# Will this change to a Trainium2 kernel pass its check?

The kernel runs 3 model parts in a row (w2v, aftf, olmo1) on the 8 cores of one Trainium2 chip. It is written with Tile and Bass and kept as a source tree under src/, which a build step joins into one file. The check builds it, runs it in the instruction-level simulator with the race detector on, and compares the outputs with a reference. The source before the change passes.

## The change

~~~diff
--- a/src/w2v/attend.py
+++ b/src/w2v/attend.py
@@ -8,26 +8,26 @@
 from src.w2v.qkv import Heads, Projection
 ENTER = [
     *(("C", 0), ("X", 0), ("N", 0, "p"), ("W", 0), ("C", 1), ("X", 1), ("N", 1, "a"), ("C", 2), ("X", 2), ("T", 0), ("C", 3), ("N", 2, "p"), ("X", 3)),
-    *(("T", 1), ("C", 4), ("B", 0, 2), ("W", 1), ("X", 4), ("Q", 0, 0, 0), ("N", 3, "p"), ("C", 5), ("Q", 0, 0, 1), ("K", 0, 0, 0), ("N", 4, "d")),
-    *(("K", 0, 0, 1), ("C", 6), ("T", 2), ("X", 5, 6), ("T", 3), ("W", 2), ("B", 2, 3), ("C", 7), ("V", 0, 0, 0), ("V", 0, 0, 1), ("T", 4), ("N", 5, "p")),
-    *(("N", 6, "d"), ("C", 8), ("L", 8), ("A",), ("X", 7, 8), ("Q", 0, 1, 0), ("C", 9), ("X", 9), ("Q", 0, 1, 1), ("N", 7, "p"), ("T", 6), ("K", 0, 1, 0)),
-    *(("K", 0, 1, 1), ("N", 9, "d"), ("T", 5), ("N", 8, "p"), ("T", 7)),
+    *(("T", 1), ("C", 4), ("W", 1), ("X", 4), ("T", 2), ("B", 0, 2), ("Q", 0, 0, 0), ("N", 3, "p"), ("C", 5), ("Q", 0, 0, 1), ("K", 0, 0, 0), ("N", 4, "d")),
+    *(("K", 0, 0, 1), ("C", 6), ("X", 5, 6), ("T", 3), ("T", 4), ("W", 2), ("B", 2, 3), ("C", 7), ("V", 0, 0, 0), ("V", 0, 0, 1), ("N", 5, "p"), ("N", 6, "d")),
+    *(("Q", 0, 1, 0), ("Q", 0, 1, 1), ("C", 8), ("L", 8), ("A",), ("X", 7, 8), ("K", 0, 1, 0), ("N", 7, "p"), ("K", 0, 1, 1), ("C", 9), ("X", 9), ("T", 6)),
+    *(("N", 9, "d"), ("T", 5), ("N", 8, "p")),
 ]
+M = ("M",)
 PROJECT = [
-    *(("M",), ("M",), ("V", 0, 1, 0), ("M",), ("M",), ("T", 8), ("M",), ("Q", 1, 0, 0), ("M",), ("M",), ("Q", 1, 0, 1), ("M",), ("M",), ("K", 1, 0, 0)),
-    *(("R", 0, 0), ("M",), ("M",), ("K", 1, 0, 1), ("E", 0, 0, 0), ("M",), ("M",), ("V", 0, 1, 1), ("M",), ("M",), ("T", 9), ("L", 2), ("E", 0, 0, 1)),
-    *(("M",), ("M",), ("V", 1, 0, 0), ("M",), ("M",), ("E", 0, 0, 2), ("Q", 1, 1, 0), ("M",), ("E", 0, 0, 3), ("Q", 1, 1, 1), ("K", 1, 1, 0), ("R", 0, 1)),
-    *(("E", 0, 0, 4), ("K", 1, 1, 1), ("V", 1, 0, 1)),
+    *(M, M, ("T", 7), M, M, ("T", 8), M, M, ("T", 9), ("L", 2), M, M, ("Q", 1, 0, 0), ("R", 0, 0), M, ("Q", 1, 0, 1), M, ("Z", 0, 0), M, ("K", 1, 0, 0), M),
+    *(("E", 0, 0, 0), M, ("K", 1, 0, 1), M, ("E", 0, 0, 1), M, ("V", 0, 1, 0), M, ("E", 0, 0, 2), M, ("V", 0, 1, 1), M, ("E", 0, 0, 3), M, ("Q", 1, 1, 0), M),
+    *(("Q", 1, 1, 1), ("R", 0, 1), ("E", 0, 0, 4), ("K", 1, 1, 0), ("Z", 0, 1), ("K", 1, 1, 1)),
 ]
 MIX_FIRST = [
-    *(("M",), ("M",), ("S", 0, 0), ("E", 0, 1, 0), ("M",), ("M",), ("M",), ("M",), ("S", 0, 1), ("E", 0, 1, 1), ("M",), ("M",), ("M",), ("M",)),
-    *(("V", 1, 1, 0), ("E", 0, 1, 2), ("F", 0, 0), ("M",), ("M",), ("V", 1, 1, 1), ("E", 0, 1, 3), ("F", 0, 1), ("R", 1, 0), ("M",), ("M",)),
-    *(("M",), ("M",), ("E", 0, 1, 4), ("M",), ("M",), ("S", 0, 2), ("E", 1, 0, 0), ("M",), ("M",)),
+    *(("E", 0, 1, 0), ("V", 1, 0, 0), M, M, ("V", 1, 0, 1), ("E", 0, 1, 1), M, M, ("S", 0, 0), M, M, ("E", 0, 1, 2), M, M, ("F", 0, 0), ("S", 0, 1), M, M),
+    *(("E", 0, 1, 3), M, M, ("R", 1, 0), ("V", 1, 1, 0), M, M, ("E", 0, 1, 4), ("Z", 1, 0), M, ("F", 0, 1), M, ("V", 1, 1, 1), M, M, ("S", 0, 2), ("E", 1, 0, 0)),
+    *(M, M),
 ]
 MIX_SECOND = [
-    *(("R", 1, 1), ("F", 0, 2), ("S", 0, 3), ("E", 1, 0, 1), ("F", 0, 3), ("S", 0, 4), ("E", 1, 0, 2), ("E", 1, 0, 3), ("F", 0, 4), ("E", 1, 0, 4)),
-    *(("E", 1, 1, 0), ("E", 1, 1, 1), ("S", 1, 0), ("E", 1, 1, 2), ("S", 1, 1), ("E", 1, 1, 3), ("F", 1, 0), ("S", 1, 2), ("E", 1, 1, 4), ("F", 1, 1)),
-    *(("F", 1, 2), ("S", 1, 3), ("S", 1, 4), ("F", 1, 3), ("F", 1, 4)),
+    *(("E", 1, 0, 1), ("R", 1, 1), ("S", 0, 3), ("E", 1, 0, 2), ("Z", 1, 1), ("F", 0, 2), ("S", 0, 4), ("F", 0, 3), ("E", 1, 0, 3), ("F", 0, 4)),
+    *(("E", 1, 0, 4), ("E", 1, 1, 0), ("E", 1, 1, 1), ("S", 1, 0), ("E", 1, 1, 2), ("S", 1, 1), ("F", 1, 0), ("E", 1, 1, 3), ("S", 1, 2), ("F", 1, 1)),
+    *(("E", 1, 1, 4), ("F", 1, 2), ("S", 1, 3), ("S", 1, 4), ("F", 1, 3), ("F", 1, 4)),
 ]
 def attend(env, more_loads, own):
     tables.switch(env, tables.LOGEXP)
@@ -57,7 +57,8 @@
         "K": lambda *at: proj.queries_or_keys(1, *at),
         "V": proj.values,
         "M": maxima.step,
-        "R": maxima.rows,
+        "R": maxima.turn,
+        "Z": maxima.place,
         "E": mixing.exponentials,
         "S": mixing.sums,
         "F": mixing.turn,
@@ -67,6 +68,7 @@
             steps[kind](*at)
     follow(ENTER)
     follow(PROJECT)
+    proj.last_bank()
     maxima.more_banks()
     follow(MIX_FIRST)
     mixing.more_banks()
--- a/src/w2v/maxima.py
+++ b/src/w2v/maxima.py
@@ -2,27 +2,28 @@
 from src.w2v.config import CHUNKS, E, HALF, HEADS, SEG, SEG_TILES, SEGS
 class Maxima:
     def __init__(self, env, space, heads):
-        self.env, self.heads = env, heads
+        self.env, self.heads, self.turned = env, heads, {}
         self.part = [space.tile([P, SEG_TILES, HEADS, 2], F32, f"max_part{s}") for s in range(SEGS)]
         self.minus = space.tile([P, SEG_TILES, P], BF16, "max_minus")
         self.ps = env.arena.banks((6, 7), [P, HALF], F32, "max_ps")
         env.nc.gpsimd.memset(self.minus[:], 0.0)
         self.units = [(s, i, c, h) for s in range(SEGS) for i in range(SEG_TILES) for c in range(2) for h in range(HEADS)]
     def more_banks(self):
-        self.ps = self.env.arena.banks((2, 3, 6, 7), [P, HALF], F32, "max_ps")
+        self.ps = self.env.arena.banks((6, 7, 2), [P, HALF], F32, "max_ps")
     def step(self):
         nc, (s, i, c, h) = self.env.nc, self.units.pop(0)
         ps, row, col = self.ps(), s * SEG + i * P, s * SEG + c * HALF
         nc.tensor.matmul(ps[:], self.heads.q[:, h, row : row + P], self.heads.k[:, h, col : col + HALF], start=True, stop=True)
         nc.vector.tensor_reduce(self.part[s][:, i, 1 - h, c : c + 1], ps[:], axis=AX.X, op=ALU.max)
-    def rows(self, s, c):
+    def turn(self, s, c):
         nc, (first, last) = self.env.nc, CHUNKS[s][c]
         nc.vector.tensor_reduce(self.minus[:, first:last, ::E], self.part[s][:, first:last], axis=AX.X, op=ALU.max, negate=True)
-        ps = self.env.arena.bank(5, [P, last - first, P], BF16, "max_turn")
+        ps = self.turned[s, c] = self.env.arena.bank(5, [P, last - first, P], BF16, "max_turn")
         for i in range(first, last):
             nc.tensor.transpose(ps[:, i - first, :], self.minus[:, i, :], self.env.consts.identity[:])
-        flat, cols = ps[:].rearrange("p t c -> p (t c)"), slice(s * SEG + first * P, s * SEG + last * P)
-        for h, copy in enumerate((nc.scalar.copy, nc.vector.tensor_copy)):
+    def place(self, s, c):
+        (first, last), flat = CHUNKS[s][c], self.turned.pop((s, c))[:].rearrange("p t c -> p (t c)")
+        for h in range(HEADS):
             o = self.heads.other(h)
-            copy(self.heads.q[o, h, cols], flat[o, :])
+            self.env.nc.vector.tensor_copy(self.heads.q[o, h, s * SEG + first * P : s * SEG + last * P], flat[o, :])
 
--- a/src/w2v/qkv.py
+++ b/src/w2v/qkv.py
@@ -1,7 +1,7 @@
 from src.common.base import ACT, ALU, BANK, BF16, F32, KT, P
 from src.common.stream import fetch, row_runs
 from src.w2v.config import CHUNKS, E, HEADS, SEG_TILES, TILES, TOKENS
-HOW = {(0, 0, 0): "act", (0, 0, 1): "pool", (0, 1, 0): "pool", (0, 1, 1): "pool", (1, 0, 0): "act", (1, 0, 1): "dve", (1, 1, 0): "act", (1, 1, 1): "dve"}
+HOW = {(0, 0, 0): "act", (0, 0, 1): "pool", (0, 1, 0): "pool", (0, 1, 1): "pool", (1, 0, 0): "act", (1, 0, 1): "act", (1, 1, 0): "act", (1, 1, 1): "dve"}
 class Heads:
     def __init__(self, env, space):
         nc = env.nc
@@ -40,6 +40,8 @@
         fetch(env, sems(), self.rows, biases, env.nc.scalar)
     def load(self, j, sem):
         fetch(self.env, sem, self.raw[j], [(self.raw[j][:], row_runs(self.env.ins[f"w2v_w_{'qkv'[j]}"]))])
+    def last_bank(self):
+        self.vps = self.env.arena.banks((3,), [P, BANK // P, P], F32, "v_ps")
     def gained(self, j):
         g = self.gain[:].unsqueeze(2).broadcast_to([P, KT, P])
         self.env.nc.gpsimd.tensor_tensor(self.w[j][:], self.raw[j][:], g, ALU.mult)
@@ -75,11 +77,12 @@
             nc.gpsimd.tensor_copy(dst[own(1), 1, cols], dst[own(1), 0, cols])
             nc.gpsimd.memset(dst[self.heads.extra(0), 0, cols], 0.0)
             return
-        nc.scalar.activation(dst[own(0), 0, cols], ps[own(0), :n], ACT.Identity, bias=bias[own(0), :])
-        if how == "act":
-            nc.scalar.activation(dst[own(1), 1, cols], ps[own(1), :n], ACT.Identity, bias=bias[own(1), :])
-        else:
-            nc.vector.tensor_scalar(dst[own(1), 1, cols], ps[own(1), :n], bias[own(1), :], None, ALU.add)
+        for h in range(HEADS):
+            to, src, b = dst[own(h), h, cols], ps[own(h), :n], bias[own(h), :]
+            if how == "act":
+                nc.scalar.activation(to, src, ACT.Identity, bias=b)
+            else:
+                nc.vector.tensor_scalar(to, src, b, None, ALU.add)
     def values(self, s, c, half):
         nc, heads = self.env.nc, self.heads
         first, last = (s * SEG_TILES + t for t in CHUNKS[s][c])
~~~

## Review

The diff reorders the step lists in attend.py, splits the row step in maxima.py and moves PSUM banks. What does attend.py look like before the change, and in what order are the steps issued?

~~~text
$ cat -n src/w2v/attend.py | sed -n '1,80p'
1	from src.common import tables
2	from src.common.base import BF16, CORES, P
3	from src.common.warm import warm
4	from src.w2v.config import OWN
5	from src.w2v.entry import Entry
6	from src.w2v.maxima import Maxima
7	from src.w2v.mixing import Mixing
8	from src.w2v.qkv import Heads, Projection
9	ENTER = [
10	    *(("C", 0), ("X", 0), ("N", 0, "p"), ("W", 0), ("C", 1), ("X", 1), ("N", 1, "a"), ("C", 2), ("X", 2), ("T", 0), ("C", 3), ("N", 2, "p"), ("X", 3)),
11	    *(("T", 1), ("C", 4), ("B", 0, 2), ("W", 1), ("X", 4), ("Q", 0, 0, 0), ("N", 3, "p"), ("C", 5), ("Q", 0, 0, 1), ("K", 0, 0, 0), ("N", 4, "d")),
12	    *(("K", 0, 0, 1), ("C", 6), ("T", 2), ("X", 5, 6), ("T", 3), ("W", 2), ("B", 2, 3), ("C", 7), ("V", 0, 0, 0), ("V", 0, 0, 1), ("T", 4), ("N", 5, "p")),
13	    *(("N", 6, "d"), ("C", 8), ("L", 8), ("A",), ("X", 7, 8), ("Q", 0, 1, 0), ("C", 9), ("X", 9), ("Q", 0, 1, 1), ("N", 7, "p"), ("T", 6), ("K", 0, 1, 0)),
14	    *(("K", 0, 1, 1), ("N", 9, "d"), ("T", 5), ("N", 8, "p"), ("T", 7)),
15	]
16	PROJECT = [
17	    *(("M",), ("M",), ("V", 0, 1, 0), ("M",), ("M",), ("T", 8), ("M",), ("Q", 1, 0, 0), ("M",), ("M",), ("Q", 1, 0, 1), ("M",), ("M",), ("K", 1, 0, 0)),
18	    *(("R", 0, 0), ("M",), ("M",), ("K", 1, 0, 1), ("E", 0, 0, 0), ("M",), ("M",), ("V", 0, 1, 1), ("M",), ("M",), ("T", 9), ("L", 2), ("E", 0, 0, 1)),
19	    *(("M",), ("M",), ("V", 1, 0, 0), ("M",), ("M",), ("E", 0, 0, 2), ("Q", 1, 1, 0), ("M",), ("E", 0, 0, 3), ("Q", 1, 1, 1), ("K", 1, 1, 0), ("R", 0, 1)),
20	    *(("E", 0, 0, 4), ("K", 1, 1, 1), ("V", 1, 0, 1)),
21	]
22	MIX_FIRST = [
23	    *(("M",), ("M",), ("S", 0, 0), ("E", 0, 1, 0), ("M",), ("M",), ("M",), ("M",), ("S", 0, 1), ("E", 0, 1, 1), ("M",), ("M",), ("M",), ("M",)),
24	    *(("V", 1, 1, 0), ("E", 0, 1, 2), ("F", 0, 0), ("M",), ("M",), ("V", 1, 1, 1), ("E", 0, 1, 3), ("F", 0, 1), ("R", 1, 0), ("M",), ("M",)),
25	    *(("M",), ("M",), ("E", 0, 1, 4), ("M",), ("M",), ("S", 0, 2), ("E", 1, 0, 0), ("M",), ("M",)),
26	]
27	MIX_SECOND = [
28	    *(("R", 1, 1), ("F", 0, 2), ("S", 0, 3), ("E", 1, 0, 1), ("F", 0, 3), ("S", 0, 4), ("E", 1, 0, 2), ("E", 1, 0, 3), ("F", 0, 4), ("E", 1, 0, 4)),
29	    *(("E", 1, 1, 0), ("E", 1, 1, 1), ("S", 1, 0), ("E", 1, 1, 2), ("S", 1, 1), ("E", 1, 1, 3), ("F", 1, 0), ("S", 1, 2), ("E", 1, 1, 4), ("F", 1, 1)),
30	    *(("F", 1, 2), ("S", 1, 3), ("S", 1, 4), ("F", 1, 3), ("F", 1, 4)),
31	]
32	def attend(env, more_loads, own):
33	    tables.switch(env, tables.LOGEXP)
34	    work, ring = env.arena.space("work"), env.arena.space("ring", skip=env.arena.base_of_slot(8))
35	    entry = Entry(env, ring)
36	    warm(env, 7, 9.0)
37	    heads = Heads(env, work)
38	    proj = Projection(env, ring, entry.h, heads)
39	    sems = [env.stream.lend() for _ in range(14)]
40	    for kind in "xxxqxxkxvxx":
41	        entry.load(sems.pop()) if kind == "x" else proj.load("qkv".index(kind), sems.pop())
42	    proj.load_vectors(sems.pop)
43	    mix = work.tile([P, CORES, OWN], BF16, "mix")
44	    maxima = Maxima(env, work, heads)
45	    mixing = Mixing(env, work, ring, heads, proj.bias[:, 2:3], mix)
46	    norms = dict(d=env.nc.vector, p=env.nc.gpsimd, a=env.nc.scalar)
47	    steps = {
48	        "C": entry.statistics,
49	        "X": entry.columns_of,
50	        "N": lambda t, e: entry.norm(t, norms[e]),
51	        "A": more_loads,
52	        "W": proj.gained,
53	        "B": proj.biases,
54	        "L": lambda n: env.stream.more(n, entry.stats.last),
55	        "T": entry.turn,
56	        "Q": lambda *at: proj.queries_or_keys(0, *at),
57	        "K": lambda *at: proj.queries_or_keys(1, *at),
58	        "V": proj.values,
59	        "M": maxima.step,
60	        "R": maxima.rows,
61	        "E": mixing.exponentials,
62	        "S": mixing.sums,
63	        "F": mixing.turn,
64	    }
65	    def follow(names):
66	        for kind, *at in names:
67	            steps[kind](*at)
68	    follow(ENTER)
69	    follow(PROJECT)
70	    maxima.more_banks()
71	    follow(MIX_FIRST)
72	    mixing.more_banks()
73	    follow(MIX_SECOND)
74	    env.links.scatter([(own[:], mix[:])], "R p S a -> S p R a")
~~~

The diff adds last_bank and changes the copies out of PSUM there. Which banks, buffers and engines do the projection steps use before the change?

~~~text
$ cat -n src/w2v/qkv.py | sed -n '1,80p'
1	from src.common.base import ACT, ALU, BANK, BF16, F32, KT, P
2	from src.common.stream import fetch, row_runs
3	from src.w2v.config import CHUNKS, E, HEADS, SEG_TILES, TILES, TOKENS
4	HOW = {(0, 0, 0): "act", (0, 0, 1): "pool", (0, 1, 0): "pool", (0, 1, 1): "pool", (1, 0, 0): "act", (1, 0, 1): "dve", (1, 1, 0): "act", (1, 1, 1): "dve"}
5	class Heads:
6	    def __init__(self, env, space):
7	        nc = env.nc
8	        self.q = space.tile([P, HEADS, TOKENS], BF16, "q_heads")
9	        self.k = space.tile([P, HEADS, TOKENS], BF16, "k_heads")
10	        self.v = space.tile([P, TILES, HEADS, E + 1], BF16, "v_heads")
11	        for h in range(HEADS):
12	            nc.vector.memset(self.q[self.other(h), h, :], 0.0)
13	            nc.vector.memset(self.k[self.other(h), h, :], 0.0)
14	            nc.gpsimd.memset(self.k[self.extra(h), h, :], 1.0)
15	        nc.vector.memset(self.v[:, :, :, E : E + 1], 1.0)
16	    @staticmethod
17	    def own(h):
18	        return slice(E * h, E * h + E)
19	    @staticmethod
20	    def other(h):
21	        return slice(E * (1 - h), E * (1 - h) + E)
22	    @staticmethod
23	    def extra(h):
24	        return slice(E * (1 - h), E * (1 - h) + 1)
25	class Projection:
26	    def __init__(self, env, space, h, heads):
27	        self.env, self.h, self.heads, self.open = env, h, heads, {}
28	        self.raw, self.w = ([space.tile([P, KT, P], BF16, f"qkv_{n}{j}") for j in range(3)] for n in ("raw", "gained"))
29	        self.bias = env.hold.tile([P, 3], F32, "qkv_bias")
30	        self.ps = env.arena.banks((2, 3), [P, BANK], F32, "qk_ps")
31	        self.vps = env.arena.banks((4,), [P, BANK // P, P], F32, "v_ps")
32	    def load_vectors(self, sems):
33	        env = self.env
34	        self.gain, self.shift = (env.hold.tile([P, KT], BF16, f"norm_{n}") for n in "gb")
35	        self.rows = env.hold.tile([3, P], BF16, "qkv_bias_rows")
36	        order = "(p k) -> p k"
37	        for tile, name in ((self.gain, "w2v_g_a"), (self.shift, "w2v_b_a")):
38	            fetch(env, sems(), tile, [(tile[:], env.ins[name][:].rearrange(order, p=P))], env.nc.scalar)
39	        biases = [(self.rows[j : j + 1, :], env.ins[f"w2v_b_{n}"][:].unsqueeze(0)) for j, n in enumerate("qkv")]
40	        fetch(env, sems(), self.rows, biases, env.nc.scalar)
41	    def load(self, j, sem):
42	        fetch(self.env, sem, self.raw[j], [(self.raw[j][:], row_runs(self.env.ins[f"w2v_w_{'qkv'[j]}"]))])
43	    def gained(self, j):
44	        g = self.gain[:].unsqueeze(2).broadcast_to([P, KT, P])
45	        self.env.nc.gpsimd.tensor_tensor(self.w[j][:], self.raw[j][:], g, ALU.mult)
46	    def biases(self, first, last):
47	        env, nc, shift = self.env, self.env.nc, self.shift
48	        if first == 0:
49	            self.own = env.hold.tile([P, 3], F32, "qkv_own_bias")
50	            turned = env.arena.bank(5, [P, 4], BF16, "bias_turn")
51	            nc.tensor.transpose(turned[:, 0:3], self.rows[:], env.consts.identity[0:3, 0:3])
52	            nc.vector.tensor_copy(self.own[:], turned[:, 0:3])
53	        ps = env.arena.bank(6, [P, 3], F32, "bias_ps")
54	        for j in range(first, last):
55	            for k in range(KT):
56	                nc.tensor.matmul(ps[:, j : j + 1], self.raw[j][:, k, :], shift[:, k : k + 1], start=k == 0, stop=k == KT - 1)
57	        nc.vector.tensor_tensor(self.bias[:, first:last], ps[:, first:last], self.own[:, first:last], ALU.add)
58	    def _half(self, key, half, new):
59	        if half == 0:
60	            self.open[key] = new()
61	        return self.open[key], range(half * KT // 2, (half + 1) * KT // 2)
62	    def queries_or_keys(self, j, s, c, half):
63	        nc, heads = self.env.nc, self.heads
64	        ps, ks = self._half((j, s, c), half, self.ps)
65	        first, last = (s * SEG_TILES + t for t in CHUNKS[s][c])
66	        at, n, dst = first * P, (last - first) * P, (heads.q, heads.k)[j]
67	        for k in ks:
68	            nc.tensor.matmul(ps[:, :n], self.w[j][:, k, :], self.h[:, k, at : at + n], start=k == 0, stop=k == KT - 1)
69	        if half:
70	            self._spread(dst, ps, slice(at, at + n), n, self.bias[:, j : j + 1], HOW[j, s, c])
71	    def _spread(self, dst, ps, cols, n, bias, how):
72	        nc, own = self.env.nc, self.heads.own
73	        if how == "pool":
74	            nc.scalar.activation(dst[:, 0, cols], ps[:, :n], ACT.Identity, bias=bias)
75	            nc.gpsimd.tensor_copy(dst[own(1), 1, cols], dst[own(1), 0, cols])
76	            nc.gpsimd.memset(dst[self.heads.extra(0), 0, cols], 0.0)
77	            return
78	        nc.scalar.activation(dst[own(0), 0, cols], ps[own(0), :n], ACT.Identity, bias=bias[own(0), :])
79	        if how == "act":
80	            nc.scalar.activation(dst[own(1), 1, cols], ps[own(1), :n], ACT.Identity, bias=bias[own(1), :])
~~~

The change calls arena.banks with other bank numbers and arena.bank still with 5. Where in src are these two defined and which call sites name which banks?

~~~text
$ grep -rnE 'arena|def banks?\b' src
src/olmo1/plan.py:14:        self.space = self.env.arena.space("work")
src/olmo1/finish.py:12:    ps = env.arena.bank(4 + t, [P, OUT], F32, "share_ps")
src/olmo1/glu.py:9:        self.sides = [[env.arena.bank(2 * side + i, [P, TOKENS], F32, f"glu_ps{side}{i}") for i in range(2)] for side in range(2)]
src/olmo1/glu.py:64:        return [self.env.arena.bank(4 * (1 - t) + c, [P, BANK], F32, "down_ps") for c in range(WIDTH // BANK)]
src/schedule.py:3:from src.common.arena import SIDE, SLOTS, Arena
src/schedule.py:17:    env.arena = Arena(stack, tc)
src/schedule.py:18:    env.hold = env.arena.space("hold")
src/schedule.py:22:    env.stream = Stream(env, env.arena.space("ring").turns(SLOTS, [P, SLOT], BF16, "slot"))
src/schedule.py:29:            side = env.arena.space("lands", skip=SIDE)
src/common/norm.py:39:        self.stat = lambda what: env.arena.bank(bank, [P, self.n], F32, f"{name}_{what}")
src/common/norm.py:72:    ps = env.arena.bank(bank, [P, tiles], F32, f"{name}_ps")
src/common/warm.py:5:    ps = env.arena.bank(bank, [P, BANK], F32, "warm_ps")
src/common/arena.py:14:        self.sbuf = stack.enter_context(tc.sbuf_pool(name="arena", bufs=1))
src/common/arena.py:27:    def bank(self, number, shape, dtype, name):
src/common/arena.py:30:    def banks(self, numbers, shape, dtype, name):
src/common/arena.py:39:    def __init__(self, arena, zone, at, end):
src/common/arena.py:40:        self.arena, self.zone, self.at, self.end = arena, zone, at, end
src/common/arena.py:47:        return self.arena.sbuf.tile(shape, dtype, name=name, offset=self._take(shape, dtype))
src/common/arena.py:50:        return Turns(lambda i: self.arena.sbuf.tile(shape, dtype, name=name, offset=places[i % n]))
src/common/arena.py:55:        return Space(self.arena, self.zone, at, self.at)
src/common/arena.py:57:        return Space(self.arena, self.zone, self.at, self.end)
src/common/stream.py:1:from src.common.arena import SLOTS
src/common/mlp.py:21:        self.ups = [env.arena.bank(b, [P, n], F32, f"{name}_up{b}") for b in banks]
src/common/lands.py:6:        space = env.arena.space("lands")
src/common/lands.py:14:        nc, space = env.nc, env.arena.space("lands")
src/common/lands.py:25:        space = env.arena.space("lands")
src/common/project.py:6:        self.held = [env.arena.bank(b, [P, self.per, n], F32, f"{name}{i}") for i, b in enumerate(numbers)]
src/common/rows.py:4:    ps = env.arena.bank(bank, [tokens, KT, P], BF16, f"{name}_ps")
src/common/rows.py:12:    ps = env.arena.bank(bank, [P, KT, tokens], BF16, f"{name}_ps")
src/common/columns.py:21:        ps = env.arena.bank(bank, [P, total], BF16, f"turn_{group}")
src/common/env.py:9:    arena: Any = None
src/aftf/near.py:22:            ps = self.env.arena.bank(3 + r % 2, [P, TILES, P], BF16, "near_turn")
src/aftf/mlp.py:9:        work = env.arena.space("work")
src/aftf/mlp.py:11:        self.ups = [env.arena.bank(i, [P, TOKENS], F32, f"aftf_up_ps{i}") for i in range(HID_TILES)]
src/aftf/mlp.py:33:        banks = [env.arena.bank(b, [P, TOKENS], F32, f"aftf_down_ps{b}") for b in (4, 5, 6)]
src/aftf/mlp.py:54:        nc, ps, first = self.env.nc, self.env.arena.bank(4, [P, 2, KT // 2 * OWN], F32, "aftf_sum_ps"), None
src/aftf/features.py:19:        ps = self.env.arena.bank(bank, [P, TOKENS], F32, f"aftf_proj{j}")
src/aftf/features.py:41:        ps = self.env.arena.bank(bank, [P, TILES, P], BF16, f"{name}_turn")
src/aftf/features.py:52:        acc = self.env.arena.bank(bank, [P, TOKENS], F32, f"{name}_ps")
src/build.py:3:The modules import each other as usual, by full path: "from src.common.arena import place", "from src.common import arena".
(56 lines in all)
~~~

The grep puts bank and banks at src/common/arena.py:27 and :30; its list was cut at 40 of 56, so the w2v call sites are not complete. How do bank and banks place a tile, and does a new tile on a bank replace the older one?

~~~text
$ cat -n src/common/arena.py | sed -n '1,75p'
1	from math import prod
2	from concourse import mybir
3	from src.common.base import KIB
4	SLOT_BYTES = 8 * KIB
5	SLOTS = 17
6	ZONES = dict(hold=11 * KIB, lands=24 * KIB + 512, work=36 * KIB, ring=SLOTS * SLOT_BYTES)
7	SIDE = 12 * KIB
8	LIMIT = 207 * KIB + 768
9	ALIGN = 32
10	BANK_BYTES = 2 * KIB
11	class Arena:
12	    def __init__(self, stack, tc):
13	        assert sum(ZONES.values()) <= LIMIT, sum(ZONES.values())
14	        self.sbuf = stack.enter_context(tc.sbuf_pool(name="arena", bufs=1))
15	        self.psum = stack.enter_context(tc.psum_pool(name="banks", bufs=1))
16	        self.base, at = {}, 0
17	        for name, size in ZONES.items():
18	            self.base[name] = at
19	            at += size
20	    @staticmethod
21	    def base_of_slot(n):
22	        return n * SLOT_BYTES
23	    def space(self, zone, skip=0, size=None):
24	        end = self.base[zone] + (ZONES[zone] if size is None else skip + size)
25	        assert end <= self.base[zone] + ZONES[zone]
26	        return Space(self, zone, self.base[zone] + skip, end)
27	    def bank(self, number, shape, dtype, name):
28	        assert number * BANK_BYTES + prod(shape[1:]) * mybir.dt.size(dtype) <= 8 * BANK_BYTES
29	        return self.psum.tile(shape, dtype, name=name, offset=number * BANK_BYTES)
30	    def banks(self, numbers, shape, dtype, name):
31	        return Turns(lambda i: self.bank(numbers[i % len(numbers)], shape, dtype, name))
32	class Turns:
33	    def __init__(self, make):
34	        self.make, self.count = make, 0
35	    def __call__(self):
36	        self.count += 1
37	        return self.make(self.count - 1)
38	class Space:
39	    def __init__(self, arena, zone, at, end):
40	        self.arena, self.zone, self.at, self.end = arena, zone, at, end
41	    def _take(self, shape, dtype):
42	        at, size = self.at, prod(shape[1:]) * mybir.dt.size(dtype)
43	        self.at += -(-size // ALIGN) * ALIGN
44	        assert self.at <= self.end, f"{self.zone}: {self.at - self.end} bytes too many"
45	        return at
46	    def tile(self, shape, dtype, name):
47	        return self.arena.sbuf.tile(shape, dtype, name=name, offset=self._take(shape, dtype))
48	    def turns(self, n, shape, dtype, name):
49	        places = [self._take(shape, dtype) for _ in range(n)]
50	        return Turns(lambda i: self.arena.sbuf.tile(shape, dtype, name=name, offset=places[i % n]))
51	    def sub(self, size):
52	        at = self.at
53	        self.at += -(-size // ALIGN) * ALIGN
54	        assert self.at <= self.end
55	        return Space(self.arena, self.zone, at, self.at)
56	    def over(self):
57	        return Space(self.arena, self.zone, self.at, self.end)
~~~

qkv.py:30-31 gives banks 2 and 3 to q and k and bank 4 to v. How do values and the rest of _spread in qkv.py end?

~~~text
$ cat -n src/w2v/qkv.py | sed -n '80,110p'
80	            nc.scalar.activation(dst[own(1), 1, cols], ps[own(1), :n], ACT.Identity, bias=bias[own(1), :])
81	        else:
82	            nc.vector.tensor_scalar(dst[own(1), 1, cols], ps[own(1), :n], bias[own(1), :], None, ALU.add)
83	    def values(self, s, c, half):
84	        nc, heads = self.env.nc, self.heads
85	        first, last = (s * SEG_TILES + t for t in CHUNKS[s][c])
86	        if half == 0:
87	            self.open["v", s, c] = self.vps()
88	        ps, middle = self.open["v", s, c], (first + last) // 2
89	        for t in range(*((first, middle) if half == 0 else (middle, last))):
90	            for k in range(KT):
91	                nc.tensor.matmul(ps[:, t - first, :], self.h[:, k, t * P : (t + 1) * P], self.w[2][:, k, :], start=k == 0, stop=k == KT - 1)
92	        if half:
93	            src = ps[:, : last - first, :].rearrange("p t (h e) -> p t h e", h=HEADS)
94	            nc.scalar.copy(heads.v[:, first:last, :, 0:E], src)
~~~

In attend.py:44-45 Maxima and Mixing share the heads object. What does the unchanged maxima.py do in step and rows, and which tiles does it read and write?

~~~text
$ cat -n src/w2v/maxima.py | sed -n '1,40p'
1	from src.common.base import ALU, AX, BF16, F32, P
2	from src.w2v.config import CHUNKS, E, HALF, HEADS, SEG, SEG_TILES, SEGS
3	class Maxima:
4	    def __init__(self, env, space, heads):
5	        self.env, self.heads = env, heads
6	        self.part = [space.tile([P, SEG_TILES, HEADS, 2], F32, f"max_part{s}") for s in range(SEGS)]
7	        self.minus = space.tile([P, SEG_TILES, P], BF16, "max_minus")
8	        self.ps = env.arena.banks((6, 7), [P, HALF], F32, "max_ps")
9	        env.nc.gpsimd.memset(self.minus[:], 0.0)
10	        self.units = [(s, i, c, h) for s in range(SEGS) for i in range(SEG_TILES) for c in range(2) for h in range(HEADS)]
11	    def more_banks(self):
12	        self.ps = self.env.arena.banks((2, 3, 6, 7), [P, HALF], F32, "max_ps")
13	    def step(self):
14	        nc, (s, i, c, h) = self.env.nc, self.units.pop(0)
15	        ps, row, col = self.ps(), s * SEG + i * P, s * SEG + c * HALF
16	        nc.tensor.matmul(ps[:], self.heads.q[:, h, row : row + P], self.heads.k[:, h, col : col + HALF], start=True, stop=True)
17	        nc.vector.tensor_reduce(self.part[s][:, i, 1 - h, c : c + 1], ps[:], axis=AX.X, op=ALU.max)
18	    def rows(self, s, c):
19	        nc, (first, last) = self.env.nc, CHUNKS[s][c]
20	        nc.vector.tensor_reduce(self.minus[:, first:last, ::E], self.part[s][:, first:last], axis=AX.X, op=ALU.max, negate=True)
21	        ps = self.env.arena.bank(5, [P, last - first, P], BF16, "max_turn")
22	        for i in range(first, last):
23	            nc.tensor.transpose(ps[:, i - first, :], self.minus[:, i, :], self.env.consts.identity[:])
24	        flat, cols = ps[:].rearrange("p t c -> p (t c)"), slice(s * SEG + first * P, s * SEG + last * P)
25	        for h, copy in enumerate((nc.scalar.copy, nc.vector.tensor_copy)):
26	            o = self.heads.other(h)
27	            copy(self.heads.q[o, h, cols], flat[o, :])
~~~

In attend.py:61-63 the E, S and F steps are methods of Mixing. Which banks does mixing.py open, and what do exponentials, sums and turn need to be ready beforehand?

~~~text
$ cat -n src/w2v/mixing.py | sed -n '1,80p'
1	from src.common.base import ACT, ALU, BANK, BF16, CORES, F32, P
2	from src.w2v.config import CHUNKS, E, HEADS, SCALE, SEG, SEG_TILES, SEGS, TAIL
3	class Mixing:
4	    def __init__(self, env, space, wide_space, heads, bias, mix):
5	        self.env, self.heads, self.bias, self.mix = env, heads, bias, mix
6	        (first, second), (third, last) = CHUNKS
7	        assert first[1] - first[0] == last[1] - last[0]
8	        width = lambda chunk: [P, SEG_TILES, HEADS, (chunk[1] - chunk[0]) * P]
9	        turn = space.turns(1, width(first), BF16, "exp_narrow")
10	        wide = [wide_space.tile(width(chunk), BF16, f"exp_wide{s}") for s, chunk in enumerate((second, third))]
11	        self.ex = [[turn(), wide[0]], [wide[1], turn()]]
12	        self.rec = space.turns(2, [P, HEADS], F32, "mix_rec")
13	        self.rows = space.turns(2, [P, HEADS, E], BF16, "mix_rows")
14	        self.ps = env.arena.banks((0,), [P, HEADS, BANK], F32, "exp_ps")
15	        self.sum = env.arena.banks((4,), [P, HEADS, E + 1], F32, "mix_ps")
16	        self.turn_ps = env.arena.banks((5,), [P, P], BF16, "mix_turn")
17	        self.open = {}
18	    def exponentials(self, s, c, j):
19	        nc, heads, ps = self.env.nc, self.heads, self.ps()
20	        a, b = (s * SEG + t * P for t in CHUNKS[s][c])
21	        key = s * SEG + j * P
22	        for h in range(HEADS):
23	            nc.tensor.matmul(ps[:, h, : b - a], heads.k[:, h, key : key + P], heads.q[:, h, a:b], start=True, stop=True)
24	        nc.scalar.activation(self.ex[s][c][:, j], ps[:, :, : b - a], ACT.Exp, scale=SCALE)
25	    def more_banks(self):
26	        self.ps = self.env.arena.banks((2, 0), [P, HEADS, BANK], F32, "exp_ps")
27	        self.sum = self.env.arena.banks((4, 6), [P, HEADS, E + 1], F32, "mix_ps")
28	        self.turn_ps = self.env.arena.banks((5, 7), [P, P], BF16, "mix_turn")
29	    def sums(self, s, i):
30	        nc = self.env.nc
31	        c = next(c for c, (a, b) in enumerate(CHUNKS[s]) if a <= i < b)
32	        at, ps = (i - CHUNKS[s][c][0]) * P, self.sum()
33	        for h in range(HEADS):
34	            for j in range(SEG_TILES):
35	                v = self.heads.v[:, s * SEG_TILES + j, h, :]
36	                nc.tensor.matmul(ps[:, h, :], self.ex[s][c][:, j, h, at : at + P], v, start=j == 0, stop=j == SEG_TILES - 1)
37	        rec, rows = self.rec(), self.rows()
38	        self.open[s, i] = rows
39	        nc.vector.reciprocal(rec[:], ps[:, :, E])
40	        nc.vector.tensor_tensor(rows[:], ps[:, :, 0:E], rec[:].unsqueeze(2).broadcast_to([P, HEADS, E]), ALU.mult)
41	    def turn(self, s, i):
42	        nc, rows, tp = self.env.nc, self.open.pop((s, i)), self.turn_ps()
43	        nc.tensor.transpose(tp[:], rows[:].rearrange("p h e -> p (h e)"), self.env.consts.identity[:])
44	        t = s * SEG_TILES + i
45	        if t < CORES:
46	            dst = self.mix[:, t, TAIL:].rearrange("p (two t) -> p two t", two=2)
47	            src = tp[:].rearrange("p (t two) -> p two t", two=2)
48	        else:
49	            first = (t - CORES) * (P // TAIL)
50	            dst = self.mix[:, first : first + P // TAIL, 0:TAIL]
51	            src = tp[:].rearrange("p (o t) -> p o t", t=TAIL)
52	        nc.scalar.activation(dst, src, ACT.Identity, bias=self.bias)
~~~

In attend.py:48-55 the C, X, N and T steps are methods of Entry, and the change moves T 2, T 4, T 7 and T 9. Which banks and buffers does entry.py rotate for them?

~~~text
$ cat -n src/w2v/entry.py | sed -n '1,80p'
1	from src.common.base import ACT, ALU, BF16, D, F32, KT, P
2	from src.common.norm import RowStats
3	from src.common.stream import fetch
4	from src.w2v.config import EPS, TOKENS
5	LOADS = ((0, 1), (1, 1), (2, 1), (3, 1), (4, 1), (5, 2), (7, 2), (9, 1))
6	class Entry:
7	    def __init__(self, env, space):
8	        self.env, self.x, self.loads = env, [], []
9	        for first, count in LOADS:
10	            tile = space.tile([P, count, D], BF16, f"x_rows{first}")
11	            self.x += [tile[:, i, :] for i in range(count)]
12	            self.loads.append((tile, first, count))
13	        self.h = space.tile([P, KT, TOKENS], BF16, "h_all")
14	        self.stats, self.columns = RowStats(env, space, 2, 3), {}
15	        self.shift = space.turns(2, [P, 1], F32, "row_shift")
16	        self.turned = env.arena.banks((0, 1), [P, KT, P], BF16, "turned")
17	    def load(self, sem):
18	        x, (tile, at, count) = self.env.ins["w2v_x"][:, :].rearrange("(t p) d -> p t d", p=P), self.loads.pop(0)
19	        fetch(self.env, sem, tile, [(tile[:], x[:, at : at + count, :])])
20	    def statistics(self, t):
21	        self.stats.take(self.x[t], t)
22	    def columns_of(self, *tiles):
23	        self.columns |= self.stats.close(EPS)
24	        assert all(t in self.columns for t in tiles), tiles
25	    def norm(self, t, engine):
26	        x, (minus, rstd), scalar = self.x[t], self.columns.pop(t), self.env.nc.scalar
27	        if engine is not scalar:
28	            engine.tensor_scalar(x, x, minus, rstd, ALU.add, ALU.mult)
29	            return
30	        shift = self.shift()
31	        scalar.activation(shift[:], minus, ACT.Identity, scale=rstd)
32	        scalar.activation(x, x, ACT.Identity, bias=shift[:], scale=rstd)
33	    def turn(self, t):
34	        nc, x, ps = self.env.nc, self.x[t], self.turned()
35	        for k in range(KT):
36	            nc.tensor.transpose(ps[:, k, :], x[:, k::KT], self.env.consts.identity[:])
37	        nc.scalar.copy(self.h[:, :, t * P : (t + 1) * P], ps[:])
~~~

The V, Q and K steps use CHUNKS and SEG_TILES, the R step uses CHUNKS, and attend.py:43 uses OWN; their values are not yet printed. What does src/w2v/config.py set them to?

~~~text
$ grep -rnE = src/w2v/config.py
2:TOKENS = 1280
3:TILES = TOKENS // P
4:SEG = 640
5:SEGS = TOKENS // SEG
6:SEG_TILES = SEG // P
7:E = 64
8:HEADS = 2
9:SCALE = 0.125
10:EPS = 1e-5
11:CHUNKS = (((0, 2), (2, 5)), ((0, 3), (3, 5)))
12:HALF = SEG // 2
13:TAIL, EVEN, ODD = 32, 64, 64
14:OWN = TAIL + EVEN + ODD
15:REST = slice(0, TAIL + EVEN)
16:NEXT = slice(TAIL + EVEN, OWN)
17:HEAD_ROWS = 1024
18:FULL = 2
19:VECTORS = ["w2v_b_o", "w2v_g_m", "w2v_b_m", "w2v_b_up", "w2v_b_down"]
~~~

Attend.py:54 shows that L calls env.stream.more with entry.stats.last, and L 2 now stands earlier in PROJECT. What does Stream do with its slots, semaphores and queues, and which bytes does a new slot take?

~~~text
$ cat -n src/common/stream.py | sed -n '1,80p'
1	from src.common.arena import SLOTS
2	from src.common.base import P
3	from src.common.order import wait_for
4	SLOT = 4096
5	class Block:
6	    def __init__(self, stream, srcs):
7	        self.stream, self.srcs, self.views, self.slot, self.over = stream, srcs, None, None, False
8	        assert all(s.shape[0] == P for s in srcs) and sum(s.shape[1] * s.shape[2] for s in srcs) <= SLOT
9	    @property
10	    def view(self):
11	        (one,) = self.views
12	        return one
13	    def done(self):
14	        self.stream.release(self)
15	def fetch(env, sem, tile, transfers, queue=None, behind=None):
16	    with env.tc.tile_critical(name="fetch", done={(sem, 16 * len(transfers)): [tile]}):
17	        wait_for(env, env.tc.active_crit_inst, behind)
18	        for dst, src in transfers:
19	            (queue or env.nc.sync).dma_start(dst, src).then_inc(sem, 16)
20	class Stream:
21	    def __init__(self, env, slots):
22	        self.env, self.slots, self.blocks, self.loaded, self.freed = env, slots, [], 0, 0
23	        self.sems = [env.tc.alloc_semaphore(f"slot{i}") for i in range(SLOTS)]
24	        self.gate, self.paused, self.lent = None, True, 0
25	    def lend(self):
26	        self.lent += 1
27	        return self.sems[SLOTS - self.lent]
28	    def plan(self, loads):
29	        new = [Block(self, src if isinstance(src, list) else [src]) for src in loads]
30	        self.blocks += new
31	        return new
32	    def fill(self, upto):
33	        while self.loaded < min(upto, len(self.blocks)):
34	            block = self.blocks[self.loaded]
35	            slot, at, block.views = self.slots(), 0, []
36	            block.slot = slot
37	            for src in block.srcs:
38	                _, k, n = src.shape
39	                block.views.append(slot[:, at : at + k * n].rearrange("p (k n) -> p k n", k=k))
40	                at += k * n
41	            fetch(self.env, self.sems[self.loaded % SLOTS], slot, list(zip(block.views, block.srcs)), behind=self.gate)
42	            self.loaded += 1
43	    def release(self, block):
44	        block.over = True
45	        while self.freed < len(self.blocks) and self.blocks[self.freed].over:
46	            self.freed += 1
47	        if not self.paused:
48	            self.fill(self.freed + SLOTS)
49	    def pause(self):
50	        self.paused = True
51	    def more(self, count, gate):
52	        self.gate = gate
53	        assert self.loaded + count <= self.freed + SLOTS
54	        self.fill(self.loaded + count)
55	    def resume(self, gate):
56	        self.paused, self.gate = False, gate
57	        self.fill(self.freed + SLOTS)
58	def row_tiles(w):
59	    return w[:, :].rearrange("(k p) n -> p k n", p=P)
60	def row_runs(w):
61	    return w[:, :].rearrange("(p k) n -> p k n", p=P)
~~~

Arena.py:29 passes an explicit offset to psum.tile, and the effect of an explicit tile offset remains open. Which pages in docs describe placing tiles at an offset, their overlap and the release of the older tile?

~~~text
$ grep -rnE 'offset=|same offset|overlapping tile|manual_schedule|placed tile' docs
(library or docs, not printed)
~~~

The grep pointed to docs/trainium-docs/programming-models/02-tile.md, lines 48 to 65 on placed tiles and line 184 on manual order. What exactly makes the first write of a placed tile wait?

~~~text
$ cat -n docs/trainium-docs/programming-models/02-tile.md | sed -n '46,68p'
(library or docs, not printed)
~~~

By the Tile page, a placed tile may be written for the first time only once every earlier tile that was written to those bytes is no longer used. Order, banks, rotating tiles and load gates worked through on the printed lines leave no conflict. Does the changed kernel pass?

## Verdict

1. The change reorders steps, splits rows into turn and place, and moves late v_ps to bank 3 and maxima to 6, 7, 2. Tile holds back a placed tile's first write until every earlier tile written to the same bytes is no longer used (02-tile.md:48); the danger is interleaved use.
2. Bank 5: no F lies between an R and its Z, so max_turn is copied before mix_turn.
3. Banks 2 to 4: K 1 1 ends in PROJECT before V 1 0 takes bank 3; V 0 1 ends before S 0 0 takes bank 4; V 1 1 and the last M precede exp_ps on banks 2 and 0.
4. Maxima: 8 M steps precede R 0 0, 20 precede R 0 1, 12 of segment 1 precede R 1 0 and 20 precede R 1 1. Each E follows the Z of its chunk; each Z follows the M steps of its rows.
5. mix_rows has two turns (mixing.py:13); S never runs more than two ahead of F. S 0 2 follows E 0 1 4, S 1 3 follows E 1 1 4. E 1 1 0 follows S 0 1 on exp_narrow.
6. L 2 overlays x rows; it follows T 0 to T 9. Semaphores 3 to 9 are reused behind C 8 or C 9, after B 0 2.
7. The interleaving weighs most and leaves no conflict.

Forecast: passes.

## The check

~~~text
tile_stack_w2v_aftf_olmo1.py: 44 modules, 1525 lines
Relative error of output 0 in the simulator: 3.455e-03
Relative error of output 1 in the simulator: 4.429e-03
Relative error of output 2 in the simulator: 5.473e-03
1 passed
~~~

## What the pass rests on

The changed kernel passed, as forecast, with relative errors from 3.455e-03 to 5.473e-03. The split of turn and place leaves max_turn live on bank 5 across other steps. Does the kernel fail if F 0 1 opens mix_turn on that bank between R 1 0 and Z 1 0?

In MIX_FIRST, F 0 1 stands behind Z 1 0, so the copies out of max_turn on bank 5 are issued before mix_turn is written there. With F 0 1 right behind R 1 0, its transpose on PE must wait for the last use of max_turn, the vector copies of Z 1 0. On the vector engine these stand behind reductions of M steps whose matmuls follow F 0 1 on PE. Both engines keep the written order, so the waits form a cycle and the build should stop.

~~~diff
--- a/src/w2v/attend.py
+++ b/src/w2v/attend.py
@@ -21,7 +21,7 @@
 ]
 MIX_FIRST = [
     *(("E", 0, 1, 0), ("V", 1, 0, 0), M, M, ("V", 1, 0, 1), ("E", 0, 1, 1), M, M, ("S", 0, 0), M, M, ("E", 0, 1, 2), M, M, ("F", 0, 0), ("S", 0, 1), M, M),
-    *(("E", 0, 1, 3), M, M, ("R", 1, 0), ("V", 1, 1, 0), M, M, ("E", 0, 1, 4), ("Z", 1, 0), M, ("F", 0, 1), M, ("V", 1, 1, 1), M, M, ("S", 0, 2), ("E", 1, 0, 0)),
+    *(("E", 0, 1, 3), M, M, ("R", 1, 0), ("F", 0, 1), ("V", 1, 1, 0), M, M, ("E", 0, 1, 4), ("Z", 1, 0), M, M, ("V", 1, 1, 1), M, M, ("S", 0, 2), ("E", 1, 0, 0)),
     *(M, M),
 ]
 MIX_SECOND = [
~~~

Deadlock at the build is likely: Tile's scheduler should report "Deadlock detected!", with the transpose of F 0 1 into mix_turn waiting for the release of max_turn on bank 5. The simulator should not run.

~~~text
tile_stack_w2v_aftf_olmo1.py: 44 modules, 1525 lines
E   concourse.bass_interp.DeadlockException: Deadlock detected!
E   Tile slot_1274 (needed by I-5709, InstRemoteWaitInc from src/common/stream.py:16) is waiting for a slot of tag 'offset=155136 bytes=8192 bufs=1 align_bytes=32' of pool 'arena' (bufs=1); live tiles on the bytes of that tag's free slots: h_all_129.
E   Tile mix_turn_921 (needed by I-922, InstMatmult from src/w2v/mixing.py:43) is waiting for a slot of tag 'offset=10240 bytes=2048 bufs=1 align_bytes=32' of pool 'banks' (bufs=1); all of that tag's slots are held by max_turn_917.
E   If the tiles on a line above must be live at the same time, raise bufs= for their tag or give some of them another tag.
E   If tiles on the same bytes must be live at the same time, give one of them other bytes, for example with offset= or a larger ring window.
Core 0 deadlocked waiting for tile slot slot_1274 (space=SB, bytes=1048576, tag=Some("offset=155136 bytes=8192 bufs=1 align_bytes=32_arena_95")) in I-5709
Core 0 deadlocked waiting for tile slot mix_turn_921 (space=PSUM, bytes=262144, tag=Some("offset=10240 bytes=2048 bufs=1 align_bytes=32_banks_98")) in I-922
(cores stuck: [0]; every core's waits and its program are in check.log)
1 failed
~~~

## Why

In src/w2v/maxima.py the change splits rows into turn (R) and place (Z), so max_turn on bank 5 stays in use across other steps. The changed src/w2v/attend.py has no F between an R and its Z, and the check passed. The try wrote F 0 1 directly behind R 1 0. The build then deadlocked: the transpose into mix_turn_921 waited for the slot held by max_turn_917, whose copies stood later, in Z 1 0, behind the reductions of two M steps. That these M steps close the cycle is likely, but no run isolates it, nor the other bank moves or the load order.

In both versions that passed, the copies out of each max_turn were written before the next mix_turn transpose; with F 0 1 written between R 1 0 and Z 1 0, the build deadlocked.

Read before the verdict: src/w2v/attend.py:1-80, src/w2v/qkv.py:1-80, src/common/arena.py:1-75, src/w2v/qkv.py:80-110, src/w2v/maxima.py:1-40, src/w2v/mixing.py:1-80, src/w2v/entry.py:1-80, src/common/stream.py:1-80, docs/trainium-docs/programming-models/02-tile.md:46-68.
